# Will this change to a Trainium2 kernel pass its check?

The kernel runs 4 model parts in a row (falcon, t5enc, olmo, t5dec) on the 8 cores of one Trainium2 chip. It is written with Tile and Bass and kept as a source tree under src/, which a build step joins into one file. The check builds it, runs it in the instruction-level simulator with the race detector on, and compares the outputs with a reference. The source before the change passes.

## The change

~~~diff
--- a/src/olmo/final.py
+++ b/src/olmo/final.py
@@ -27,7 +27,7 @@
     x = s.tile("x_next", [P, D], key="mix_all0")
     s.ex.land(x)
     tokens_to_all(s.ex, "x_next", x[:], src)
-    s.ex.arrive("x_next")
+    s.ex.arrive("x_next", hold=True)
     s.prog.next_x = NextX([x[:]])
 def store_x(s):
     store_rows(s.tc, [(s.prog.outs[2][0:P, :], s.prog.next_x.rows[0])])
--- a/src/olmo/plan.py
+++ b/src/olmo/plan.py
@@ -19,7 +19,7 @@
     tot=6, keys=(0, 4), queries=(1, 7), sc=((2, 3), (6, 0)), pt=((4, 1), (4, 5)), mx=((2, 3), (6, 7)),
     x2=((0, 1, 2, 3), (4, 5, 6, 7)), y=(4, 5), gu=range(8),
     dn=(((0,), (1,), (2,), (3,)), ((5,), (6,), (7, 2), (5, 3))),
-    oss=(6, 0), ft=(7, 6), fo=(5, 1),
+    oss=(0, 0), ft=(1, 6), fo=(4, 1),
 )
 def plan():
     fixed, at = {name: int(at * KB) for name, at in SBUF.items()}, 180 * KB
--- a/src/olmo/stages.py
+++ b/src/olmo/stages.py
@@ -40,7 +40,7 @@
     s.y_own = [s.tile(f"y_own{i}", [P, YW], F32) for i in range(NT)]
     s.part_all0 = s.tile("part_all0", [P, N_CORES, CW])
     s.part_all1 = [s.tile(f"part_all1_{n}", [P, 512], key="part_all1", plus=n * KB) for n in range(4)]
-    s.ex.open(9, [*s.mix_all, *s.y_all, *s.y_own, s.part_all0, *s.part_all1])
+    s.ex.open(14, [*s.mix_all, *s.y_all, *s.y_own, s.part_all0, *s.part_all1])
 def queries_keys_values(s, load):
     start(s)
     s.ssq_all = s.tile("ssq_all", [4 * N_CORES, P], F32)
@@ -157,7 +157,7 @@
     finish_hidden(s, range(14, KD))
     for i in range(NT):
         s.ex.broadcast("part0", s.y_own[i][:], s.ys[i][:], TOKENS, group="parts")
-def down_and_rows(s, fill, load):
+def down_and_rows(s, fill, share, load):
     s.nc.scalar.preload_act_table_set("natural_log_exp_and_others")
     s.late = s.tile("late", [P, 4, CW], F32)
     part = lambda i, n: s.tile(f"part{i}_{n}", [P, 512], key="part", plus=(4 * i + n) * KB)
@@ -176,23 +176,24 @@
     for n in range(2):
         down(s, 1, n)
         send_part(n, "part1")
+    square_rows(s, add_partials(s), 0)
+    own_sums(s, 0)
+    own_rows(s, 0)
     down(s, 1, 2)
     send_part(2, "part1")
     s.ex.arrive("part1")
+    rows0 = s.tile("rows0", [P, CW])
+    norm_and_add(s, 0, rows0[:])
+    rows_to_all(s, rows0[:])
     for c in range(2):
         down(s, 1, 3, c)
         send_part(3, "part13", slice(c * CW, (c + 1) * CW))
     s.ex.arrive("part13")
-    square_rows(s, add_partials(s), 0)
-    own_sums(s, 0)
-    own_rows(s, 0)
-    rows0 = s.tile("rows0", [P, CW])
-    norm_and_add(s, 0, rows0[:])
     own_sums(s, 1)
-    rows_to_all(s, rows0[:])
-    load(s.prog.next_x.rows)
+    own_rows(s, 1)
+    share()
+    load()
     store_x(s)
-    own_rows(s, 1)
     fill("rows")
     s.slots = s.mix_all[1][:].rearrange("p r h t -> p r (h t)")
     s.prog.late_landing = [s.mix_all[1]]
--- a/src/schedule.py
+++ b/src/schedule.py
@@ -18,7 +18,7 @@
     ("olmo", olmo.output_projection, ("t5dec", t5dec.fill), ("t5enc", t5enc.stores)),
     ("t5dec", t5dec.early),
     ("olmo", olmo.hidden),
-    ("olmo", olmo.down_and_rows, ("t5dec", t5dec.fill), ("t5dec", t5dec.early_behind)),
+    ("olmo", olmo.down_and_rows, ("t5dec", t5dec.fill), ("t5dec", t5dec.share), ("t5dec", t5dec.early_behind)),
     ("t5dec", t5dec.early_rest),
     ("t5dec", t5dec.self_attention, ("olmo", olmo.last_sums), ("olmo", olmo.last_norm), ("olmo", olmo.last_rows)),
     ("t5dec", t5dec.cross),
--- a/src/t5dec/memory.py
+++ b/src/t5dec/memory.py
@@ -13,7 +13,9 @@
     for part, ps in enumerate(banks):
         split_copy(st.nc, memT[:, block(part, 8), :], ps, 5)
 def share_tiles(st, tiles):
-    moves = [(f"mem{n}", st.t[f"memT{n}"][:], st.t[f"memT{OWN_TILES + n}"][:]) for n in tiles]
+    theirs = [st.tile(f"memT{OWN_TILES + n}", [P, KD, P]) for n in tiles]
+    st.ex.land(*theirs)
+    moves = [(f"mem{n}", st.t[f"memT{n}"][:], there[:]) for n, there in zip(tiles, theirs)]
     st.ex.send(to_sibling(moves), "shared", forget=True)
     for n in tiles:
         st.ex.arrive(f"mem{n}")
--- a/src/t5dec/plan.py
+++ b/src/t5dec/plan.py
@@ -35,8 +35,7 @@
 def first_loads(st):
     return row(st, "g_a", D) + square(st, "wq") + square(st, "wk") + square(st, "wv")
 def next_loads(st):
-    gains = row(st, "g_c", CW) + row(st, "g_m", CW)
-    return square(st, "wcv") + gains + square(st, "wo") + square(st, "wcq")
+    return square(st, "wcv") + row(st, "g_c", CW) + row(st, "g_m", CW) + square(st, "wo")
 def ffn(st, n):
     slots = lambda src: by_rows(st.ins[src])[:, 4 * n : 4 * n + 4, :]
     return [st.filled(f"{name}{n}", [P, 4, FL], slots(src)) for name, src in (("wg", "w_gate"), ("wu", "w_up"))]
--- a/src/t5dec/project.py
+++ b/src/t5dec/project.py
@@ -21,7 +21,7 @@
             out=u[:, m, :], in0=ps[m][:], scalar=gain[:, m : m + 1], in1=resg[:, m, :], op0=ALU.mult, op1=ALU.add
         )
         send(m, u)
-        nc.vector.tensor_tensor(out=xT[:, m, :], in0=ps[m][:], in1=res[:, m, :], op=ALU.add)
+        st.projected = nc.vector.tensor_tensor(out=xT[:, m, :], in0=ps[m][:], in1=res[:, m, :], op=ALU.add)
         nc.scalar.activation(out=sq[:, m, :], in_=xT[:, m, :], func=ACTF.Square)
     return xT, sq
 def square_row(st, name, sq):
--- a/src/t5dec/stages.py
+++ b/src/t5dec/stages.py
@@ -35,8 +35,10 @@
     units(st, UNITS_EARLY[wait], wait if wait in UNIT_BANKS else "tail")
 def early(st):
     st.stream.load(first_loads(st), desc=DESC)
-def early_behind(st, gate):
-    st.stream.load(next_loads(st), gate=gate, desc=DESC)
+def share(st):
+    share_tiles(st, range(OWN_TILES))
+def early_behind(st):
+    st.stream.load(next_loads(st), gate=[st.t[f"memT{n}"][:] for n in range(OWN_TILES, RT)], desc=DESC)
 def early_rest(st):
     st.stream.load(ffn(st, 0), desc=DESC)
 def open_block(st):
@@ -46,9 +48,8 @@
     st.rows1, st.rows2 = (st.tile(name, [N_CORES, T], F32) for name in ("rows1", "rows2"))
     st.hid_all = st.tile("hid_all", [P, KF, T])
     st.outg = st.tile("outg", [P, N_CORES, CW])
-    theirs = [st.tile(f"memT{n}", [P, KD, P]) for n in range(OWN_TILES, RT)]
     st.arriving = [st.mix1_all, st.u1_all, st.rows1, st.mix2_all, st.u2_all, st.rows2, st.hid_all]
-    st.ex.open(23, [*st.arriving, *theirs, st.outg, *st.prog.late_landing])
+    st.ex.open(18, [*st.arriving, st.outg, *st.prog.late_landing])
 def flat(t):
     return t[:].rearrange("p k t -> p (k t)")
 def part(t, n):
@@ -73,8 +74,6 @@
     st.ex.settle_all()
     open_block(st)
     st.ex.exchange("mix1", flat(st.mix1_all), flat(mix1), SPREAD, group="mix1")
-    share_tiles(st, range(OWN_TILES))
-    st.stream.load(square(st, "wco"), gate=[st.mix1_all[:]], desc=DESC)
     norm()
     units(st, UNITS_B)
     send()
@@ -86,11 +85,11 @@
     x0g = gained_residual(st, "x0g", x0, g_c)
     parts = [(slice(0, T), lambda k: st.mix1_all[:, k, :])]
     st.x1, sq1 = project_residual(st, "o", "wo", parts, x0, x0g, g_c, send_u1)
+    st.stream.load(square(st, "wcq") + square(st, "wco"), after=st.projected, desc=DESC)
     units(st, UNITS_C[0])
     st.ex.exchange("q1", st.rows1[:], square_row(st, "o", sq1)[:], ROWS)
     st.x1g = gained_residual(st, "x1g", st.x1, g_m)
     units(st, UNITS_C[1])
-    st.ex.settle("shared")
 def cross(st):
     rest = ffn(st, 1) + ffn(st, 2) + ffn(st, 3) + w_down(st, DOWN_AHEAD)
     st.stream.load(rest, gate=[st.u1_all[:], st.rows1[:]], desc=DESC)
~~~

## Review

The diff reorders down_and_rows in src/olmo/stages.py, moves the memT sharing before the loads, and changes two open counts and three bank entries. What do lines 150 to 229 of that file issue, in which order, and which tiles and semaphores do those statements name?

~~~text
$ cat -n src/olmo/stages.py | sed -n '150,229p'
150	    for q, evac in enumerate((act, act, dve, dve)):
151	        y_part(s, 1, q, evac)
152	    gate_up(s, early, range(0, 2), slice(P, T))
153	    gate_up_open(s, late)
154	    gate_up(s, late, range(0, 2))
155	    gate_up(s, range(0, 8), range(2, 14))
156	    s.nc.scalar.preload_act_table_set("silu_and_others")
157	    finish_hidden(s, range(14, KD))
158	    for i in range(NT):
159	        s.ex.broadcast("part0", s.y_own[i][:], s.ys[i][:], TOKENS, group="parts")
160	def down_and_rows(s, fill, load):
161	    s.nc.scalar.preload_act_table_set("natural_log_exp_and_others")
162	    s.late = s.tile("late", [P, 4, CW], F32)
163	    part = lambda i, n: s.tile(f"part{i}_{n}", [P, 512], key="part", plus=(4 * i + n) * KB)
164	    s.part = [[part(i, n) for n in range(4)] for i in range(NT)]
165	    def send_part(n, name, cols=slice(0, 512)):
166	        s.ex.broadcast(name, s.part_all1[n][:, cols], s.part[1][n][:, cols], TOKENS_STACKED, group="parts")
167	    s.own_ss = {}
168	    down_late_last(s, 0, (0, 1, 2))
169	    for n in range(4):
170	        if n == 3:
171	            down(s, 0, n)
172	        for b in (2 * n, 2 * n + 1):
173	            src = s.part[0][n][:, (b - 2 * n) * CW : (b - 2 * n + 1) * CW]
174	            s.ex.broadcast("part0", s.part_all0[b::8, :, :], src, TOKENS_BY_SENDER, group="parts")
175	    s.ex.arrive("part0")
176	    for n in range(2):
177	        down(s, 1, n)
178	        send_part(n, "part1")
179	    down(s, 1, 2)
180	    send_part(2, "part1")
181	    s.ex.arrive("part1")
182	    for c in range(2):
183	        down(s, 1, 3, c)
184	        send_part(3, "part13", slice(c * CW, (c + 1) * CW))
185	    s.ex.arrive("part13")
186	    square_rows(s, add_partials(s), 0)
187	    own_sums(s, 0)
188	    own_rows(s, 0)
189	    rows0 = s.tile("rows0", [P, CW])
190	    norm_and_add(s, 0, rows0[:])
191	    own_sums(s, 1)
192	    rows_to_all(s, rows0[:])
193	    load(s.prog.next_x.rows)
194	    store_x(s)
195	    own_rows(s, 1)
196	    fill("rows")
197	    s.slots = s.mix_all[1][:].rearrange("p r h t -> p r (h t)")
198	    s.prog.late_landing = [s.mix_all[1]]
199	def last_sums(s):
200	    fo = s.bank("fo", [P, CW], n=1)
201	    for n in range(4):
202	        fold(s, fo, n)
203	    square_rows(s, fo[:], 1)
204	def last_norm(s):
205	    norm_and_add(s, 1, s.slots[:, 0, :])
206	def last_rows(s):
207	    rows_to_rank0(s, s.slots)
~~~

Lines 160 to 198 show the old order: arrive part0, part1, part13, then square_rows, own_sums 0, own_rows 0, norm_and_add, own_sums 1, rows_to_all, load, store_x, own_rows 1. The diff changes a function of src/olmo/final.py. Which tiles, banks and semaphores do these helpers use, and where does x_next arrive?

~~~text
$ cat -n src/olmo/final.py | sed -n '1,75p'
1	from src.common.config import ALU, CW, D, F32, N_CORES, P
2	from src.common.handover import NextX, store_rows, to_rank0, tokens_to_all
3	from src.common.norms import inv_root_act, square_sums
4	from src.common.pe import accumulate
5	from src.olmo.config import EPS, TOK
6	def add_partials(s):
7	    ps = s.bank("fo", [P, CW], n=0)
8	    accumulate(s.nc, ps[:], ((s.const.ident[:], s.part_all0[:, r, :]) for r in range(N_CORES)))
9	    return ps[:]
10	def fold(s, ps, n):
11	    for b in (2 * n, 2 * n + 1):
12	        rows = s.part_all1[n][:, (b - 2 * n) * CW : (b - 2 * n + 1) * CW]
13	        accumulate(s.nc, ps[:], [(s.fold[:, 8 - b : 8 - b + P], rows)], start=b == 0, stop=b == 7)
14	def square_rows(s, y, i):
15	    st = s.fs[i] = s.tile(f"fs{i}", [P, 2], F32)
16	    square_sums(s.nc, s.tile("junk", [P, CW])[:], y, st[:, 0:1])
17	    s.nc.vector.tensor_tensor(out=s.late[:, 2 + i, :], in0=y, in1=s.gm[:], op=ALU.mult)
18	def norm_and_add(s, i, out):
19	    st, t = s.fs[i], s.late[:, 2 + i, :]
20	    total = s.bank("ft", [P, 1], n=i)
21	    accumulate(s.nc, total[:], [(s.blk[:], st[:, 0:1])])
22	    inv_root_act(s.nc, st[:, 1:2], total[:], 1.0 / D, EPS)
23	    s.nc.vector.scalar_tensor_tensor(
24	        out=out, in0=t, scalar=st[:, 1:2], in1=s.late[:, i, :], op0=ALU.mult, op1=ALU.add
25	    )
26	def rows_to_all(s, src):
27	    x = s.tile("x_next", [P, D], key="mix_all0")
28	    s.ex.land(x)
29	    tokens_to_all(s.ex, "x_next", x[:], src)
30	    s.ex.arrive("x_next")
31	    s.prog.next_x = NextX([x[:]])
32	def store_x(s):
33	    store_rows(s.tc, [(s.prog.outs[2][0:P, :], s.prog.next_x.rows[0])])
34	def rows_to_rank0(s, slots):
35	    def stores(ranks):
36	        at = P + ranks[0] * TOK
37	        out = s.prog.outs[2][at : at + len(ranks) * TOK, :].rearrange("(r t) (b c) -> (t b) r c", t=TOK, b=8)
38	        return [(out, slots[:, ranks[0] : ranks[-1] + 1, :])]
39	    sets = {None: range(0, 1), "rows_near": range(1, 4), "rows_far": range(4, 8)}
40	    to_rank0(s.ex, sets, [(slots[:, 0, :], lambda rank: slots[:, rank, :])], own=False, stores=stores)
~~~

The diff passes hold to arrive, changes two open counts, calls land on the memT tiles and drops a settle of shared. Where are arrive, land, open, settle, settle_all and hold defined and called across src/, and which other places name memT or x_next?

~~~text
$ grep -rnE 'def (arrive|land|open|settle|settle_all|send|exchange|broadcast|bank|filled|load|tile)\b|hold|\.ex\.(open|settle|land|settle_all)\(|memT|x_next|next_x' src
src/common/arena.py:42:    def tile(self, plan, name, shape, dtype=BF16, key=None, plus=0, bufs=1):
src/common/arena.py:47:    def bank(self, name, index, shape, dtype=F32):
src/common/gated.py:2:    relay, name, done, count, depth, products, activate, multiply, scale=None, between=None, hold_gpsimd=0
src/common/gated.py:23:        if hold_gpsimd:
src/common/gated.py:24:            relay.wait(nc.gpsimd, "pe", hold_gpsimd)
src/common/stream.py:23:    def load(self, loads, *, depth=RING, desc=None, gate=(), after=None):
src/common/exchange.py:19:    def open(self, slots, landing, alternate=False):
src/common/exchange.py:33:    def land(self, *tiles):
src/common/exchange.py:48:    def broadcast(self, name, dst, src, pattern, group=None):
src/common/exchange.py:61:    def send(self, plan, group=None, then=None, engines=(ENG.Pool,), forget=False):
src/common/exchange.py:93:    def arrive(self, name, aps=None, hold=False):
src/common/exchange.py:97:            self.slot(name), counts[0], acquire=zones if aps is None else aps, block_collective=hold
src/common/exchange.py:104:    def exchange(self, name, dst, src, pattern, group=None):
src/common/exchange.py:107:    def settle(self, name):
src/common/exchange.py:123:    def settle_all(self):
src/common/program.py:15:        self.next_x = None
src/common/program.py:38:    def tile(self, name, shape, dtype=BF16, **how):
src/common/program.py:43:    def filled(self, name, shape, src, out=None, **how):
src/common/program.py:49:    def bank(self, name, shape, dtype=F32, n=()):
src/common/planner.py:79:                assert (opener, tag) in held, f"planner: {o.name} closes {opener.name}, which holds no bank"
src/common/planner.py:90:    def open(self):
src/common/planner.py:119:    def load(self, name, mbytes, loads, deps=(), prio=0, pace=None, lag=2.3, parts=False, after=None):
src/common/planner.py:123:    def send(self, name, emit, deps, prio, lag):
src/common/planner.py:125:    def exchange(self, name, plan, group, zones, deps, prio, lag):
src/common/planner.py:130:    def settle(self, name, group, sent, us, prio):
src/common/planner.py:132:        return self.op(name, {"pool": (0.1, self.scoped(name, lambda: self.ex.settle(group)))}, [a], prio)
src/t5dec/stages.py:49:    theirs = [st.tile(f"memT{n}", [P, KD, P]) for n in range(OWN_TILES, RT)]
src/t5dec/stages.py:51:    st.ex.open(23, [*st.arriving, *theirs, st.outg, *st.prog.late_landing])
src/t5dec/stages.py:57:    [st.x] = st.prog.next_x.rows
src/t5dec/stages.py:73:    st.ex.settle_all()
src/t5dec/stages.py:81:    st.ex.settle("mix1")
src/t5dec/stages.py:93:    st.ex.settle("shared")
src/t5dec/plan.py:7:    **{f"memT{n}": (164, 168, 172, 176, 148, 152, 156, 160)[n] for n in range(RT)},
src/t5dec/memory.py:10:    memT = st.tile(f"memT{n}", [P, KD, P])
src/t5dec/memory.py:14:        split_copy(st.nc, memT[:, block(part, 8), :], ps, 5)
src/t5dec/memory.py:16:    moves = [(f"mem{n}", st.t[f"memT{n}"][:], st.t[f"memT{OWN_TILES + n}"][:]) for n in tiles]
src/t5dec/memory.py:21:    return st.t[f"memT{j}"][:, k, :]
src/build.py:158:def load(name):
src/olmo/stages.py:25:    s.x, s.xown = s.prog.next_x.rows, s.prog.next_x.own
src/olmo/stages.py:37:    s.ex.settle_all()
(65 lines in all)
~~~

The grep placed open at line 19, land 33, send 61, arrive 93 and settle 107 of src/common/exchange.py, and final.py lines 6 to 31 gave the tiles fo, ft, late, fs, x_next at key mix_all0. How do slots, zones and pending sends work in src/common/exchange.py?

~~~text
$ cat -n src/common/exchange.py | sed -n '1,80p'
1	from contextlib import ExitStack
2	import concourse.bass as bass
3	from concourse import mybir
4	from src.common.config import CHIP, ENG, N_CORES
5	from src.common.routes import ARMS, address, mask_of, rank_of
6	BY_SENDER = dict(repeat="R p f -> S p R f")
7	ROWS = dict(repeat="R p f -> S (R p) f")
8	SPREAD = dict(repeat="R (i j) f -> S (R i) (j f)", sizes={"i": 16, "j": 8})
9	TOKENS = dict(rearrange="R (S t) c -> S (t R) c")
10	TOKENS_STACKED = dict(rearrange="R (S t) c -> S (R t) c")
11	TOKENS_BY_SENDER = dict(rearrange="R (S t) c -> S t R c")
12	OWN_SENDS = "own sends"
13	class Group:
14	    def __init__(self, slot):
15	        self.slot, self.due, self.sources = slot, dict.fromkeys(range(N_CORES), 0), {r: [] for r in range(N_CORES)}
16	class Exchange:
17	    def __init__(self, tc):
18	        self.tc, self.cc = tc, None
19	    def open(self, slots, landing, alternate=False):
20	        self.close()
21	        self.landing, self.block = [t[:] for t in landing], ExitStack()
22	        self.cc = self.block.enter_context(
23	            self.tc.collective(
24	                replica_groups=CHIP, sems=slots, shared_outs=self.landing, alternate_barrier_sems=alternate
25	            )
26	        )
27	        self.slots, self.owed, self.groups, self.sent = {}, {}, {}, {}
28	    def close(self):
29	        if self.cc is not None:
30	            assert len(self.slots) == len(self.cc.sems) and not self.owed, (len(self.slots), list(self.owed))
31	            self.block.close()
32	            self.cc = None
33	    def land(self, *tiles):
34	        self.landing.extend(t[:] for t in tiles)
35	    def slot(self, name):
36	        if name not in self.slots:
37	            assert len(self.slots) < len(self.cc.sems), f"{name}: the block has {len(self.slots)} semaphores"
38	            self.slots[name] = self.cc.sems[len(self.slots)]
39	        return self.slots[name]
40	    def _group(self, name):
41	        if name not in self.groups:
42	            self.groups[name] = Group(self.slot(("settled", name)))
43	        return self.groups[name]
44	    def _owe(self, name, rank, count, aps):
45	        counts, zones = self.owed.setdefault(name, (dict.fromkeys(range(N_CORES), 0), []))
46	        counts[rank] += count
47	        zones.extend(ap for ap in aps if not any(ap is one for one in zones))
48	    def broadcast(self, name, dst, src, pattern, group=None):
49	        one = group and self._group(group)
50	        count = self.cc.remote_dma_broadcast_einops(
51	            dst, src, remote_sem=self.slot(name), local_sem=one.slot if one else None, **pattern
52	        )
53	        trigger = self.cc.last_trigger.ins
54	        self.sent.setdefault(name, []).append(trigger)
55	        self.tc.add_to_no_dep_group(OWN_SENDS, trigger)
56	        for rank in range(N_CORES):
57	            self._owe(name, rank, count, [dst])
58	            if one:
59	                one.due[rank] += self.tc.nc.gpsimd.remote_dma_broadcast_local_sem_inc
60	                one.sources[rank].append(src)
61	    def send(self, plan, group=None, then=None, engines=(ENG.Pool,), forget=False):
62	        one, seen = group and self._group(group), set()
63	        steps = {rank: plan(rank) for rank in range(N_CORES)}
64	        for rank, sends in steps.items():
65	            for name, moves in sends:
66	                self.slot(name)
67	                for lanes, _, dsts in moves:
68	                    for to, dst in dsts:
69	                        self._owe(name, to, len(lanes), [dst])
70	        for arm in self.tc.SwitchCoreId(list(engines), n=ARMS):
71	            rank = rank_of(arm)
72	            for name, moves in steps[rank]:
73	                transfers, taken = [], 0
74	                for lanes, src, dsts in moves:
75	                    mask = mask_of(lanes)
76	                    assert not mask & taken, (name, rank, lanes)
77	                    taken |= mask
78	                    to = []
79	                    for core, dst in dsts:
80	                        rid, pnc = address(arm, core, mask)
~~~

The earlier grep put memT offsets at line 7 of src/t5dec/plan.py, and the diff moves memT4 to memT7 to an earlier land. Which tiles of src/t5dec/plan.py lie in bytes 148 to 180 KB?

~~~text
$ cat -n src/t5dec/plan.py | sed -n '1,70p'
1	from src.common.arena import Plan
2	from src.common.config import CW, D, KB, KD, P
3	from src.common.stream import by_rows, one_row
4	from src.t5dec.config import FL, RT
5	SBUF = {
6	    **{f"mem{n}": (76, 80, 84, 112)[n] for n in range(4)}, "wck": 8, "kT": 52, "v": 96, "squares": 100,
7	    **{f"memT{n}": (164, 168, 172, 176, 148, 152, 156, 160)[n] for n in range(RT)},
8	    "wq": 64, "wk": 72, "wv": 80, "wcq": 88, "wcv": 104, "wo": 112, "wco": 120,
9	    "g_a_row": 16, "g_c_row": 180, "g_m_row": 180.5,
10	    "wg0": 0, "wu0": 20, "wg1": 25, "wu1": 132, "wg2": 64, "wu2": 69, "wg3": 74, "wu3": 79,
11	    **{f"wd{n}": at for n, at in enumerate((8, 10.5, 13, 5, 104, 106.5, 109, 15.5))},
12	    "cs_p0": 84, "cs_p1": 86, "cs_p2": 88, "cs_p3": 90, "cs_pT0": 92, "cs_pT1": 94, "cs_pT2": 114, "cs_pT3": 116,
13	    **{f"{name}{n}": 164 + 0.5 * (3 * n + i) for n in range(5) for i, name in enumerate(("gs", "gl", "us"))},
14	}
15	BANKS = dict(
16	    g_a=5, hT=(4, 5), qsT=2, rsb1=5, ksT=3, ss=(2, 3), vs=2, ss_r=4, ss_p=5, ss_m=4,
17	    mem=((0, 1), (7, 4), (0, 1), (7, 4)), xs=5, g_c=5, g_m=4, o=(2, 3), o_row=4,
18	    qc=(2, 3), rs2=4, cs=((4, 6), (2, 4)), cs_p=((1, 6), (1, 2)), cs_m=(7, 3), cs_x=(0, 6), co=(2, 4), co_row=5,
19	    x2n=(0, 1), ff=(2, 4, 5, 6, 7), ff_up=3, rs3=0, rsb3=1, down=(0, 1),
20	)
21	UNIT_BANKS = {"mix": (7, 6), "y": (6,), "tail": (4, 3), "own": (0, 1), "cross": (0,)}
22	COPIED_BY_DVE = ("tail", "cross")
23	def plan():
24	    fixed = {name: int(at * KB) for name, at in SBUF.items()}
25	    small = [(137, 148), (181, 204.875), (31, 52), (56, 64)]
26	    return Plan(fixed, [(int(lo * KB), int(hi * KB)) for lo, hi in small], BANKS)
27	def square(st, name):
28	    return [st.filled(name, [P, KD, CW], by_rows(st.ins[name[0] + "_" + name[1:]]))]
29	def row(st, name, width):
30	    return [st.filled(f"{name}_row", [1, width], one_row(st.ins[name]))]
31	def mem(st, n):
32	    return [st.filled(f"mem{n}", [P, D], st.ins["mem"][P * n : P * n + P, :])]
33	def source_loads(st):
34	    return [one for n in range(4) for one in mem(st, n)]
35	def first_loads(st):
36	    return row(st, "g_a", D) + square(st, "wq") + square(st, "wk") + square(st, "wv")
37	def next_loads(st):
38	    gains = row(st, "g_c", CW) + row(st, "g_m", CW)
39	    return square(st, "wcv") + gains + square(st, "wo") + square(st, "wcq")
40	def ffn(st, n):
41	    slots = lambda src: by_rows(st.ins[src])[:, 4 * n : 4 * n + 4, :]
42	    return [st.filled(f"{name}{n}", [P, 4, FL], slots(src)) for name, src in (("wg", "w_gate"), ("wu", "w_up"))]
43	def w_down(st, parts):
44	    src = by_rows(st.ins["w_down"])
45	    return [st.filled(f"wd{n}", [P, 5, CW], src[:, 5 * n : 5 * n + 5, :]) for n in parts]
~~~

The diff changes oss, ft and fo in src/olmo/plan.py, and the offsets of the olmo program decide which bytes overlap with memT4 to memT7 and with x_next. Which offsets and bank numbers stand in src/olmo/plan.py?

~~~text
$ cat -n src/olmo/plan.py | sed -n '1,60p'
1	from src.common.arena import X_AT, Plan
2	from src.common.config import CW, D, KB, KD, P, block
3	from src.common.stream import Load, by_blocks, one_row
4	from src.olmo.config import E, F, LOAD_DEPTH
5	SBUF = dict(
6	    xT=0,
7	    w_q0=32, w_q1=36, w_k0=40, w_k1=44, w_v0=48, w_v1=52, ang4=56, comb=57,
8	    prob0=32, prob1=33, qh0=35, kh0=35.5, qh1=36, kh1=36.5, wo=56,
9	    x2T=32, hT=40, part=44, yn0=44, yn1=48, late=56,
10	    w_gate=64, w_up=96,
11	    **{f"{name}{i}": 88 + 4 * i + n for i in range(2) for n, name in enumerate(("ca_q", "sa_q", "ca_k", "sa_k"))},
12	    rot_a=120, rot_b=121, qr0=122, qr1=123, kr0=124, kr1=125,
13	    mix_all1=132, part_all0=136,
14	    wd0=0, wd1=140, wd2=148, wd3=156,
15	)
16	LANDING = dict(y_all0=4160, y_all1=4160, y_own0=544, y_own1=544, ssq_all=512, part_all1=4 * KB)
17	BANKS = dict(
18	    xt=(4, 5, 6, 7), q=(0, 2), k=(1, 3), v=(4, 5), ang=3, gb=(1, 2), gm=7, st=6,
19	    tot=6, keys=(0, 4), queries=(1, 7), sc=((2, 3), (6, 0)), pt=((4, 1), (4, 5)), mx=((2, 3), (6, 7)),
20	    x2=((0, 1, 2, 3), (4, 5, 6, 7)), y=(4, 5), gu=range(8),
21	    dn=(((0,), (1,), (2,), (3,)), ((5,), (6,), (7, 2), (5, 3))),
22	    oss=(6, 0), ft=(7, 6), fo=(5, 1),
23	)
24	def plan():
25	    fixed, at = {name: int(at * KB) for name, at in SBUF.items()}, 180 * KB
26	    fixed["mix_all0"] = X_AT["t5dec"]
27	    for name, size in LANDING.items():
28	        fixed[name], at = at, at + size
29	    return Plan(fixed, [(16 * KB, 20 * KB), (at, 204 * KB + 896), (20 * KB, 31 * KB)], BANKS)
30	def first_loads(s):
31	    ins = s.ins
32	    s.grow, s.gm8, s.ang4 = s.tile("grow", [1, 3, CW]), s.tile("gm8", [8, CW]), s.tile("ang4", [64, 2, 4, 64])
33	    loads = [Load(s.grow, one_row(ins[m]), s.grow[:, j, :]) for j, m in enumerate(("g_qn", "g_kn", "g_a2"))]
34	    loads.append(Load(s.gm8, ins["g_m2"].rearrange("(b c) -> b c", b=8)))
35	    angles = lambda m: ins[m].rearrange("(a b) e -> a b e", b=4)
36	    loads += [Load(s.ang4, angles(m), s.ang4[:, j, :, :]) for j, m in enumerate(("cos", "sin"))]
37	    s.w = {}
38	    for m in ("w_q", "w_k", "w_v"):
39	        src = ins[m].rearrange("(h p k) n -> h p k n", p=P, k=8)
40	        for h in range(2):
41	            loads.append(s.filled(f"{m}{h}", [P, 8, CW], src[h]))
42	            s.w |= {(m, 8 * h + k): loads[-1].tile[:, k, :] for k in range(8)}
43	    s.stream.load(loads, depth=LOAD_DEPTH)
44	def wo_load(s):
45	    wo = s.filled("wo", [P, KD, CW], s.ins["w_o"].rearrange("(h e) n -> e h n", e=E))
46	    s.wo = wo.tile
47	    return [wo]
48	def gate_up_loads(s, cuts):
49	    loads = []
50	    views = [s.ins[m].rearrange("(r p i) n -> p r i n", p=P, i=2) for m in ("w_gate", "w_up")]
51	    for lo, hi in zip(cuts, cuts[1:]):
52	        for j, key in enumerate(("w_gate", "w_up")):
53	            name, src = f"w{'gu'[j]}{lo}", views[j][:, lo:hi, :, :]
54	            loads.append(s.filled(name, [P, hi - lo, 2, F], src, key=key, plus=lo * 4 * F))
55	            t = loads[-1].tile
56	            for r in range(lo, hi):
57	                s.wgu[j, r], s.wgu_tile[j, r] = t[:, r - lo, :, :], t
58	    return loads
59	def down_loads(s):
60	    src = by_blocks(s.ins["w_down"])
~~~

src/t5dec/plan.py line 7 puts memT4 to memT7 at 148, 152, 156 and 160 KB, and src/olmo/plan.py line 14 puts wd2 at 148 and wd3 at 156, so a sibling's memT write could meet down reads of wd2 and wd3. Does the rest of send and arrive, from line 80, make the sender wait for anything on the receiver?

~~~text
$ cat -n src/common/exchange.py | sed -n '80,140p'
80	                        rid, pnc = address(arm, core, mask)
81	                        to.append(bass.Dst(dst, rid=rid, pnc=pnc, write_sem=self.slot(name).sem))
82	                    transfers.append(bass.RemoteDMATransfer(dma_engine_mask=mask, srcs=[src], dsts=to))
83	                    if one and rank not in seen:
84	                        one.sources[rank].append(src)
85	                sent = self.cc.remote_dma_fused(transfers, local_sem=one.slot if one else None)
86	                if forget:
87	                    self.tc.declare_no_dep(sent.ins, group=OWN_SENDS, reason="no bytes in common with them")
88	                if one and rank not in seen:
89	                    one.due[rank] += taken.bit_count()
90	            seen.add(rank)
91	            if then:
92	                then(rank)
93	    def arrive(self, name, aps=None, hold=False):
94	        counts, zones = self.owed.pop(name)
95	        assert len(set(counts.values())) == 1, (name, counts)
96	        return self.cc.wait_inc(
97	            self.slot(name), counts[0], acquire=zones if aps is None else aps, block_collective=hold
98	        )
99	    def arrive_at(self, rank, name, aps):
100	        return self.cc.wait_inc(self.slot(name), self.owed[name][0][rank], acquire=aps)
101	    def forget_owed(self, names):
102	        for name in names:
103	            self.owed.pop(name, None)
104	    def exchange(self, name, dst, src, pattern, group=None):
105	        self.broadcast(name, dst, src, pattern, group)
106	        return self.arrive(name)
107	    def settle(self, name):
108	        group = self.groups[name]
109	        due, group.due = group.due, dict.fromkeys(range(N_CORES), 0)
110	        sources, group.sources = group.sources, {r: [] for r in range(N_CORES)}
111	        if len(set(due.values())) == 1:
112	            every = []
113	            for ap in (ap for r in range(N_CORES) for ap in sources[r]):
114	                if not any(ap is one for one in every):
115	                    every.append(ap)
116	            self._settled(group, due[0], every)
117	        elif any(due.values()):
118	            for arm in self.tc.SwitchCoreId([ENG.Pool], n=ARMS):
119	                self._settled(group, due[rank_of(arm)], sources[rank_of(arm)])
120	    def _settled(self, group, count, sources):
121	        if count:
122	            self.cc.wait_inc(group.slot, count, acquire_for_writing=sources, block_collective=True)
123	    def settle_all(self):
124	        for name in self.groups:
125	            self.settle(name)
126	    def forget(self, name, inst):
127	        for trigger in self.sent[name]:
128	            every = mybir.DependencyQuery.ANY_SYNC
129	            self.tc.declare_no_dep(inst.ins, trigger, query=every, reason="the arrivals cover this core's own block")
130	        return inst
131	    def forget_all(self, inst):
132	        self.tc.declare_no_dep(inst.ins, group=OWN_SENDS, reason="the arrivals cover this core's own block")
133	        return inst
~~~

Lines 93 to 98 show that arrive passes hold on as block_collective; part13 has no hold, and with forget the send is passed to declare_no_dep for the group OWN_SENDS. The sibling's last read of wd2 and wd3 therefore decides. The down of src/olmo/stages.py is likely the one of src/olmo/ffn.py: which wd chunk does down(1, 2) read and which does down(1, 3, c)?

~~~text
$ cat -n src/olmo/ffn.py | sed -n '1,80p'
1	from src.common.config import ACTF, ALU, F32, KD, P, block
2	from src.common.gated import gated_section
3	from src.common.pe import accumulate
4	from src.olmo.config import FT, T
5	def gate_up_open(s, ms):
6	    for m in ms:
7	        s.gu[m] = s.bank("gu", [P, 2, T], n=m)
8	        s.gu_fresh.add(m)
9	def _gate_up_one(s, m, k, j, cols, start):
10	    pair = (s.wgu[j, k // 2][:, k % 2, block(m)], s.x2T[:, k, cols])
11	    return accumulate(s.nc, s.gu[m][:, j, cols], [pair], start=start, stop=k == KD - 1, skip_group_check=True)
12	def gate_up(s, ms, ks, cols=slice(0, T)):
13	    for k in ks:
14	        for m in ms:
15	            for j in range(2):
16	                _gate_up_one(s, m, k, j, cols, m in s.gu_fresh)
17	                s.gu_fresh.discard(m)
18	def finish_hidden(s, ks):
19	    nc = s.nc
20	    s.hT = [s.tile(f"hT{m}", [P, T], key="hT", plus=512 * m) for m in range(FT)]
21	    sg = [s.tile(f"sg{j}", [P, T], F32) for j in range(2)]
22	    weights = list({id(s.wgu_tile[j, k // 2]): s.wgu_tile[j, k // 2] for k in ks for j in range(2)}.values())
23	    done = {("pe", FT): [*weights, s.x2T], ("act", FT): []}
24	    done |= {("mul", m + 1): [s.hT[m], s.gu[m]] for m in range(FT)}
25	    done["mul", FT] += sg
26	    silu = lambda m: nc.scalar.activation(sg[m % 2][:], s.gu[m][:, 0, :], ACTF.Silu)
27	    multiply = lambda m: nc.vector.tensor_tensor(out=s.hT[m][:], in0=s.gu[m][:, 1, :], in1=sg[m % 2][:], op=ALU.mult)
28	    products = lambda m: [_gate_up_one(s, m, k, j, slice(0, T), False) for k in ks for j in range(2)][-1]
29	    gated_section(s.relay, "hidden", done, FT, 2, products, silu, multiply, hold_gpsimd=1)
30	def down(s, i, n, part=None):
31	    halves = len(s.plan.banks["dn"][i][n])
32	    w = 512 // halves
33	    for c in range(halves) if part is None else (part,):
34	        ps = s.bank("dn", [P, w], n=(i, n, c))
35	        down_sum(s, ps, i, n * 512 + c * w, range(FT))
36	        down_copy(s, ps, i, n, c)
37	def down_sum(s, ps, i, lo, ks):
38	    weight = lambda k: s.wd[k // 2][:, k % 2, lo : lo + ps.shape[1]]
39	    pairs = ((s.hT[k][:, block(i)], weight(k)) for k in ks)
40	    accumulate(s.nc, ps[:], pairs, start=ks[0] == 0, stop=ks[-1] == FT - 1)
41	def down_copy(s, ps, i, n, c=0):
42	    w = ps.shape[1]
43	    copy = s.nc.vector.tensor_copy if (n + c) % 2 and i == 0 else s.nc.scalar.copy
44	    copy(s.part[i][n][:, c * w : (c + 1) * w], ps[:])
45	def down_late_last(s, i, ns):
46	    ps = {n: s.bank("dn", [P, 512], n=(i, n, 0)) for n in ns}
47	    for ks in (range(0, 4), range(4, 6), range(6, FT)):
48	        for n in ns:
49	            down_sum(s, ps[n], i, n * 512, ks)
50	            if ks[-1] == FT - 1:
51	                down_copy(s, ps[n], i, n)
~~~

Lines 30 to 40 of src/olmo/ffn.py answer: every down call runs over range(FT), so wd[k // 2] covers each chunk, and down(1, 3, 1) is the last printed reader of wd2 and wd3. The part13 wait without block_collective decides next: where do the libraries define wait_inc, and which lines speak of block_collective?

~~~text
$ grep -rnE 'def wait_inc|block_collective|shared_outs|_collective_block|def remote_dma_fused' lib/concourse
(library or docs, not printed)
~~~

The grep pointed to lib/concourse/tile.py, where wait_inc starts at line 727, its text speaks of block_collective at lines 746 and 771, and data_deps_only stands at line 802; open_sends.py line 656 concerns waits too. What do lines 735 to 810 say a wait with and without block_collective executes, and which later sends it orders?

~~~text
$ cat -n lib/concourse/tile.py | sed -n '735,812p'
(library or docs, not printed)
~~~

Lines 735 to 782 of lib/concourse/tile.py say that a wait on one of the block's own semaphores executes on Pool with block_collective, and that without it the marker itself executes nothing; so part13's arrive is no executing Pool wait, while x_next's with hold is one. The same grep named line 656 of lib/concourse/open_sends.py: does that file refuse a send whose receiver has not provably released the bytes, and on which evidence?

~~~text
$ cat -n lib/concourse/open_sends.py | sed -n '600,679p'
(library or docs, not printed)
~~~

Lines 649 to 660 of lib/concourse/open_sends.py concern descriptor-ring resets under unsettled sends, not the receiver's reads, so the wd2 and wd3 hazard gets no cover there. The diff's share hunk sits in src/t5dec/stages.py: do lines 1 to 80 make memT0 to memT3 before the rows fill, and do they settle the shared group before the next open?

~~~text
$ cat -n src/t5dec/stages.py | sed -n '1,80p'
1	from src.common.config import ALU, CW, F32, KD, N_CORES, P
2	from src.common.exchange import ROWS, SPREAD
3	from src.common.handover import own_columns, to_rank0
4	from src.common.order import see
5	from src.common.pe import accumulate, project_T
6	from src.common.program import Layer
7	from src.t5dec.config import (
8	    DESC, DOWN_AHEAD, DOWN_BEHIND, HALF, KF, RT, S, T, UNITS_B, UNITS_C, UNITS_EARLY, WARM_K,
9	    WARM_MIX2, WARM_S, WARM_U2, WARM_V, half,
10	)
11	from src.t5dec.cross import cross_attention
12	from src.t5dec.ffn import down_matmuls, ffn_banks, ffn_hidden, ffn_matmuls
13	from src.t5dec.memory import OWN_TILES, share_tiles, units
14	from src.t5dec.plan import UNIT_BANKS, ffn, first_loads, next_loads, plan, source_loads, square, w_down
15	from src.t5dec.project import gained_residual, project_residual, residual_by_token, square_row
16	from src.t5dec.selfatt import (
17	    act_copy, broadcast_tokens, dve_scaled, self_mix, self_probT, self_qk, self_scores, self_softmax, self_v,
18	    token_inv_rms, x_scales, x_squares, x_transposed,
19	)
20	class CrossDecoder(Layer):
21	    def __init__(self, prog):
22	        super().__init__(prog, "t5dec", plan())
23	        self.banks_of = {name: self.banks(order) for name, order in UNIT_BANKS.items()}
24	    def sum(self, out, pairs, **how):
25	        accumulate(self.nc, out, pairs, then=self.ex.forget_all, **how)
26	    def project(self, out, weight, x, **how):
27	        project_T(self.nc, out, weight, x, then=self.ex.forget_all, **how)
28	def early_source(st, gate):
29	    st.stream.load(source_loads(st), gate=gate, desc=DESC)
30	def early_weight(st):
31	    st.stream.load(square(st, "wck"), desc=DESC)
32	def fill(st, wait):
33	    if wait == "mix":
34	        st.tile("kT", [P, 2, S])
35	    units(st, UNITS_EARLY[wait], wait if wait in UNIT_BANKS else "tail")
36	def early(st):
37	    st.stream.load(first_loads(st), desc=DESC)
38	def early_behind(st, gate):
39	    st.stream.load(next_loads(st), gate=gate, desc=DESC)
40	def early_rest(st):
41	    st.stream.load(ffn(st, 0), desc=DESC)
42	def open_block(st):
43	    names = ("mix1_all", "u1_all", "u2_all")
44	    st.mix1_all, st.u1_all, st.u2_all = (st.tile(name, [P, KD, T]) for name in names)
45	    st.mix2_all = st.tile("mix2_all", [P, 2, KD, HALF])
46	    st.rows1, st.rows2 = (st.tile(name, [N_CORES, T], F32) for name in ("rows1", "rows2"))
47	    st.hid_all = st.tile("hid_all", [P, KF, T])
48	    st.outg = st.tile("outg", [P, N_CORES, CW])
49	    theirs = [st.tile(f"memT{n}", [P, KD, P]) for n in range(OWN_TILES, RT)]
50	    st.arriving = [st.mix1_all, st.u1_all, st.rows1, st.mix2_all, st.u2_all, st.rows2, st.hid_all]
51	    st.ex.open(23, [*st.arriving, *theirs, st.outg, *st.prog.late_landing])
52	def flat(t):
53	    return t[:].rearrange("p k t -> p (k t)")
54	def part(t, n):
55	    return flat(t)[:, 1024 * n : 1024 * n + 1024]
56	def self_attention(st, finish, norm, send):
57	    [st.x] = st.prog.next_x.rows
58	    own_columns(st.nc.gpsimd, st.tile("xs", [P, CW])[:], st.x, st.prog.pid(st.nc.gpsimd))
59	    st.tile("v", [P, RT, CW])
60	    ssq = x_squares(st)
61	    x_transposed(st)
62	    self_qk(st, "qsT", "wq", act_copy(st))
63	    x_scales(st, ssq)
64	    self_qk(st, "ksT", "wk", dve_scaled(st))
65	    st.keep_warm(WARM_K, 0)
66	    scores = self_scores(st)
67	    prob, sums = self_softmax(st, scores)
68	    finish()
69	    st.keep_warm(WARM_S, 0)
70	    pT, rq = self_v(st, lambda: self_probT(st, prob, sums))
71	    st.keep_warm(WARM_V, 0)
72	    mix1 = self_mix(st, pT, rq)
73	    st.ex.settle_all()
74	    open_block(st)
75	    st.ex.exchange("mix1", flat(st.mix1_all), flat(mix1), SPREAD, group="mix1")
76	    share_tiles(st, range(OWN_TILES))
77	    st.stream.load(square(st, "wco"), gate=[st.mix1_all[:]], desc=DESC)
78	    norm()
79	    units(st, UNITS_B)
80	    send()
~~~

Lines 73 to 75 of src/t5dec/stages.py settle all groups before the new block, and the counts move by four mem slots plus one shared slot (9+5=14, 23-5=18). They did not show the contents of UNITS_EARLY, so whether memT0 to memT3 precede the rows fill stays open. Does the check report a race on wd2 or wd3 against a sibling's memT write?

## Verdict

1. The change sends memT0 to memT3 inside the olmo block, after down(1, 3, c); rows_to_all, with its hold on x_next, now precedes down(1, 3, c).
2. The receiver's memT4 to memT7 lie at 148 to 164 KB (src/t5dec/plan.py:7); wd2 lies at 148 and wd3 at 156 (src/olmo/plan.py:14). src/olmo/ffn.py:35 runs each down over range(FT), so down(1, 3, 1) still reads both chunks.
3. Before, open_block listed those tiles in its open (src/t5dec/stages.py:49-51), after settle_all, with the blocks' handover likely ordering the cores.
4. Now land only extends a list (src/common/exchange.py:33-34). Of the arrivals that the changed down_and_rows announces before share(), x_next's alone has a hold; part13's arrive has no hold, and lib/concourse/tile.py:745-749 says such a marker executes nothing.
5. A sibling's x_next is traced before its down(1, 3, c), so its arrival does not show that wd2 and wd3 are released. The sender's own down proves nothing about the sibling. This weighs most and likely fires: a remote write against PE reads.
6. Slots: four mem plus one shared settle, 9+5=14 and 23-5=18; closed. The hold makes no printed cycle: x_next needs part0, not part13.
7. Open: UNITS_EARLY contents, stream.load's after, the own_sums and own_rows bodies with bank 0, and ring resets under the send's branch. Each weighs less.

Forecast: data race.

## The check

~~~text
tile_stack_falcon_t5_olmo_t5dec_b.py: 50 modules, 3269 lines
E   concourse.bass_interp.WorkerRaceCondition: Worker process crashed during simulation: 1 (exit code 1), 3 (exit code 1), 4 (exit code 1), 6 (exit code 1), 7 (exit code 1), 8 (exit code 1)
E   Worker 1 raised bass_rust.RaceCondition: Multi-core race on memT4_20503: prior op issued by core 0, current op issued by core 1 (detected on core 0)
E   WRITE(memT4_20503) without proper synchronization with prior op READ(wd2_19872) which is core 0 PE instruction #10367, but this WRITE is only synchronized with core 0 PE instructions through #10357.
E   Prior Instruction I-20478 :  PE Matmult out=[dt.float32@dn_b5_20473_set:[[256, 128], [1, 256]]] in=[dt.bfloat16@wd2_19872_set+1536:[[4096, 128], [1, 256]], dt.bfloat16@hT4_20249_set+128:[[256, 128], [1, 128]]] start_tensor_calc=False stop_tensor_calc=False tile_size=(128, 128) tile_position=(0, 0) ldweights=False  layer=timed_kernel/olmo_stages__down_and_rows
E   Current Instruction I-20528 :  PL RemoteDMAHostgenTriggerAnt wait:S[monotonic_255]>=R[Pool_monotonic_255_cnt] out=[dt.bfloat16@memT4_20503_set:[[2048, 128], [1, 2048]]] in=[dt.bfloat16@memT0_19240_set:[[2048, 128], [1, 2048]]] local_sem_update=SyncUpdate(sync_type='semaphore', id=134, ant_name='collective_9_88', update_mode='sem-add-imm', update_value=16, update_reg=None) dma_engine_masks=[65535] alu_ops=[0] n_srcs=[1] n_dsts=[1] dst_core_ids=[4] dst_routing_ids=[0] dst_write_sems=[135] dst_write_sem_names=['collective_10_88'] src_core_ids=[256] src_read_sems=[256] src_read_sem_names=['']  layer=timed_kernel/olmo_stages__down_and_rows
E   Prior READ AP: PhysicalAccessPattern(ap=[[4096, 128], [1, 256]], offset=1536, dtype=dt.bfloat16, dynamic_ap_info=None, memref='wd2_19872', memsetref='wd2_19872_set', shape_register=None, bass_ap=None)
E   Current WRITE AP: PhysicalAccessPattern(ap=[[2048, 128], [1, 2048]], offset=0, dtype=dt.bfloat16, dynamic_ap_info=None, memref='memT4_20503', memsetref='memT4_20503_set', shape_register=None, bass_ap=None)
E   Shadow view of prior READ:1525
E   Shadow view of current WRITE:2809
E   Prior Instruction Traceback:
E     File "test_sim_stack_falcon_t5_olmo_t5dec_b.py", line 1161, in test_tile_stack_falcon_t5_olmo_t5dec_b
E       _rtest()
E     File "test_sim_stack_falcon_t5_olmo_t5dec_b.py", line 867, in test_tile_stack_falcon_t5_olmo_t5dec_b
E       _ret = tile_stack_falcon_t5_olmo_t5dec_b_kernel(tc, ins, outs)
E     File "src/main.py:10, in tile_stack_falcon_t5_olmo_t5dec_b_kernel
E       schedule__run_layers(tc, ins, outs)
E     File "src/schedule.py:32, in schedule__run_layers
E       stage(layers[name], *(schedule__partial(work, layers[guest]) for guest, work in guests))
E     File "src/olmo/stages.py:189, in olmo_stages__down_and_rows
E       olmo_ffn__down(s, 1, 3, c)
E     File "src/olmo/ffn.py:35, in olmo_ffn__down
E       olmo_ffn__down_sum(s, ps, i, n * 512 + c * w, range(olmo_config__FT))
E     File "src/olmo/ffn.py:40, in olmo_ffn__down_sum
E       common_pe__accumulate(s.nc, ps[:], pairs, start=ks[0] == 0, stop=ks[-1] == olmo_config__FT - 1)
E     File "src/common/pe.py:5, in common_pe__accumulate
E       last = nc.tensor.matmul(
E   Current Instruction Traceback:
E     File "test_sim_stack_falcon_t5_olmo_t5dec_b.py", line 1161, in test_tile_stack_falcon_t5_olmo_t5dec_b
E       _rtest()
E     File "test_sim_stack_falcon_t5_olmo_t5dec_b.py", line 867, in test_tile_stack_falcon_t5_olmo_t5dec_b
E       _ret = tile_stack_falcon_t5_olmo_t5dec_b_kernel(tc, ins, outs)
E     File "src/main.py:10, in tile_stack_falcon_t5_olmo_t5dec_b_kernel
E       schedule__run_layers(tc, ins, outs)
E     File "src/schedule.py:32, in schedule__run_layers
E       stage(layers[name], *(schedule__partial(work, layers[guest]) for guest, work in guests))
E     File "src/olmo/stages.py:194, in olmo_stages__down_and_rows
E       share()
E     File "src/t5dec/stages.py:39, in t5dec_stages__share
E       t5dec_memory__share_tiles(st, range(t5dec_memory__OWN_TILES))
E     File "src/t5dec/memory.py:19, in t5dec_memory__share_tiles
...
E       send = self.tc.nc.gpsimd.remote_dma_fused(
E     File "concourse/bass.py", line 778, in checked
E   (The other workers' errors are in this exception's `raised`, and on stderr.)
1 failed
~~~

## Finding the cause

The check answered yes: core 1's write of memT4 meets core 0's read of wd2 in the matmul of down(1, 3, c), traced at src/olmo/stages.py:189. Which races do the other crashed workers report in the whole log, and is any of them on a tile other than memT and wd?

~~~text
$ grep -rnE 'RaceCondition|SemaphoreRace|without proper synchronization|Deadlock|deadlock' check.log
35:bass_rust.RaceCondition: Multi-core race on memT4_20503: prior op issued by core 5, current op issued by core 4 (detected on core 5)
105:bass_rust.RaceCondition: Multi-core race on memT4_20503: prior op issued by core 0, current op issued by core 1 (detected on core 0)
175:bass_rust.RaceCondition: Multi-core race on memT4_20503: prior op issued by core 7, current op issued by core 6 (detected on core 7)
245:bass_rust.RaceCondition: Multi-core race on memT4_20503: prior op issued by core 3, current op issued by core 2 (detected on core 3)
315:bass_rust.RaceCondition: Multi-core race on memT4_20503: prior op issued by core 6, current op issued by core 7 (detected on core 6)
385:bass_rust.RaceCondition: Multi-core race on memT4_20503: prior op issued by core 2, current op issued by core 3 (detected on core 2)
453:E   concourse.bass_interp.WorkerRaceCondition: Worker process crashed during simulation: 1 (exit code 1), 3 (exit code 1), 4 (exit code 1), 6 (exit code 1), 7 (exit code 1), 8 (exit code 1)
454:E   Worker 1 raised bass_rust.RaceCondition: Multi-core race on memT4_20503: prior op issued by core 0, current op issued by core 1 (detected on core 0)
455:E   WRITE(memT4_20503) without proper synchronization with prior op READ(wd2_19872) which is core 0 PE instruction #10367, but this WRITE is only synchronized with core 0 PE instructions through #10357.
~~~

The printed lines show six workers with a race on memT4 and no other written tile; the read tile, wd2, is named there for worker 1. A hold on part13 would put this block's later sends behind all arrivals of both halves. Where are own_sums and own_rows defined, and on which lines does part13 appear?

~~~text
$ grep -rnE 'def (own_sums|own_rows|tokens_to_all|to_sibling|load)\b|part13|\"x_next\"|X_AT|part_all1|after=|hold=' src
src/common/handover.py:10:def tokens_to_all(ex, name, x, src, group=None):
src/common/arena.py:6:X_AT = {"t5enc": 32 * KB, "olmo": 140 * KB, "olmo own": 31 * KB, "t5dec": 128 * KB}
src/common/stream.py:23:    def load(self, loads, *, depth=RING, desc=None, gate=(), after=None):
src/common/routes.py:40:def to_sibling(moves):
src/common/exchange.py:93:    def arrive(self, name, aps=None, hold=False):
src/common/planner.py:112:    def chain(self, name, scope, tag, steps, prio, after=None):
src/common/planner.py:119:    def load(self, name, mbytes, loads, deps=(), prio=0, pace=None, lag=2.3, parts=False, after=None):
src/common/planner.py:120:        how = lambda: dict(after=after()) if after else {}
src/t5dec/stages.py:88:    st.stream.load(square(st, "wcq") + square(st, "wco"), after=st.projected, desc=DESC)
src/t5dec/stages.py:105:    st.stream.load(w_down(st, DOWN_BEHIND), after=st.copied, desc=DESC)
src/build.py:158:def load(name):
src/olmo/stages.py:42:    s.part_all1 = [s.tile(f"part_all1_{n}", [P, 512], key="part_all1", plus=n * KB) for n in range(4)]
src/olmo/stages.py:43:    s.ex.open(14, [*s.mix_all, *s.y_all, *s.y_own, s.part_all0, *s.part_all1])
src/olmo/stages.py:166:        s.ex.broadcast(name, s.part_all1[n][:, cols], s.part[1][n][:, cols], TOKENS_STACKED, group="parts")
src/olmo/stages.py:190:        send_part(3, "part13", slice(c * CW, (c + 1) * CW))
src/olmo/stages.py:191:    s.ex.arrive("part13")
src/olmo/final.py:12:        rows = s.part_all1[n][:, (b - 2 * n) * CW : (b - 2 * n + 1) * CW]
src/olmo/final.py:27:    x = s.tile("x_next", [P, D], key="mix_all0")
src/olmo/final.py:29:    tokens_to_all(s.ex, "x_next", x[:], src)
src/olmo/final.py:30:    s.ex.arrive("x_next", hold=True)
src/olmo/plan.py:1:from src.common.arena import X_AT, Plan
src/olmo/plan.py:16:LANDING = dict(y_all0=4160, y_all1=4160, y_own0=544, y_own1=544, ssq_all=512, part_all1=4 * KB)
src/olmo/plan.py:26:    fixed["mix_all0"] = X_AT["t5dec"]
src/olmo/oproj.py:42:def own_sums(s, i):
src/olmo/oproj.py:45:def own_rows(s, i):
src/falcon/plan.py:1:from src.common.arena import X_AT, Plan
src/falcon/plan.py:18:    return Plan({**fixed, "rows": X_AT["t5enc"]}, [(189 * KB, 204 * KB)])
src/falcon/qkv.py:15:            late = {} if part == 0 else dict(deps=[k.share_queued], after=lambda: k.share_sent)
src/falcon/qkv.py:23:def plan_kq(k, n, name, rhs, cols, deps, prio, after=None):
src/falcon/qkv.py:61:def plan_v(k, b, lhs, deps, prio, after=None, bank="acc"):
src/falcon/qkv.py:88:    def project(b, at, after=None):
src/falcon/qkv.py:100:    plan_alibi(k, after=turned)
src/falcon/qkv.py:101:    project(0, at, after=k.keep_warm_op("warm_q", 16, [turned], 0.6))
src/falcon/qkv.py:102:    at = ln.normalize(1, (("pv", "dve"), ("pv", "act")), after=turned)
src/falcon/ln1.py:15:def plan_ln1_block(k, tag, x, loaded, prio, chunks=KD, after=None):
src/falcon/ln1.py:96:    def normalize(self, b, ways, after=None):
src/falcon/ln1.py:97:        xn, normed = plan_ln1_block(self.k, b, self.x[b], self.loaded[b], b, after=after)
src/falcon/ln1.py:102:        xn, normed = plan_ln1_block(k, tag, self.x[tag], self.loaded[tag], prio, chunks=n, after=after)
src/t5enc/stages.py:127:        "H": lambda i: e.ex.arrive(f"mix{i}", hold=True),
src/t5enc/stages.py:159:            e.ex.arrive(f"xy{NT - 1}", hold=True)
(45 lines in all)
~~~

The grep places own_sums at line 42 and own_rows at line 45 of src/olmo/oproj.py, both traced behind part13's arrive for index 1, and shows part13 at two source lines. Do their bodies issue any send that a held part13 wait would delay, and what do they read?

~~~text
$ cat -n src/olmo/oproj.py | sed -n '30,65p'
30	    v.tensor_reduce(out=st[:, 0:1], in_=ya[:, :, YC:YW], axis=AX.XY, op=ALU.add)
31	    inv_root_act(s.nc, st[:, 1:2], st[:, 0:1], 1.0 / D, EPS)
32	    yn = s.yn[i] = s.tile(f"yn{i}", [P, N_CORES, CW])
33	    for q in range(4):
34	        rr = slice(2 * q, 2 * q + 2)
35	        y = ya[:, rr, 0:YC].bitcast(BF16)
36	        v.tensor_scalar(out=yn[:, rr, :], in0=y, scalar1=st[:, 1:2], scalar2=None, op0=ALU.mult)
37	def y_part(s, i, q, evac):
38	    ps = s.x2ps[i, q]
39	    blocks = _columns(q, lambda r, h: s.yn[i][:, r, h:CW:2])
40	    turns(s.nc, ((ps[:, j, :], block) for j, block in enumerate(blocks)), s.const.ident[:], start=False)
41	    evac(s.x2T[:, 4 * q : 4 * q + 4, i * P : (i + 1) * P], ps[:])
42	def own_sums(s, i):
43	    ps = s.own_ss[i] = s.bank("oss", [P, 1], n=i)
44	    accumulate(s.nc, ps[:], ((s.blk[:], s.y_own[i][:, c : c + 1]) for c in range(YC, YW)))
45	def own_rows(s, i):
46	    yo = s.y_own[i]
47	    ss = s.tile(f"oss{i}", [P, 1], F32)
48	    inv_root_act(s.nc, ss[:], s.own_ss[i][:], 1.0 / D, EPS)
49	    s.nc.vector.scalar_tensor_tensor(
50	        out=s.late[:, i, :], in0=yo[:, 0:YC].bitcast(BF16), scalar=ss[:], in1=s.xown[:, i, :], op0=ALU.mult, op1=ALU.add
51	    )
~~~

own_sums and own_rows, lines 42 to 51 of src/olmo/oproj.py, issue no send; y_own and xown are among what they read, and own_rows writes late, so a held part13 wait delays no send of theirs. part13 is sent at line 190 inside the loop, each half after its own down(1, 3, c). Does an executing wait on it order the sibling's last wd2 and wd3 reads before the memT writes?

The race detector names core 1's RemoteDMA write of memT4 against core 0's PE read of wd2 in down(1, 3, c) at src/olmo/stages.py:189; wd2 and memT4 both start at 148 KB. Across cores the write is synchronized through PE instruction 10357, while the read is 10367. The change moved norm_and_add and rows_to_all ahead of down(1, 3, c) and put the hold on x_next, whose arrival says nothing of the sibling's later matmuls. part13 is broadcast after each of those halves is copied out, and its arrival would prove the release, but its arrive at line 191 has no hold, so the share send is not held by it on Pool.

~~~diff
--- a/src/olmo/stages.py
+++ b/src/olmo/stages.py
@@ -188,7 +188,7 @@
     for c in range(2):
         down(s, 1, 3, c)
         send_part(3, "part13", slice(c * CW, (c + 1) * CW))
-    s.ex.arrive("part13")
+    s.ex.arrive("part13", hold=True)
     own_sums(s, 1)
     own_rows(s, 1)
     share()
~~~

With the held part13 wait, each core's Pool issues share only after both halves from all ranks have arrived, so every wd2 and wd3 read in down precedes the sibling's memT writes. The race on memT4 should go, no deadlock should follow because both part13 sends stand ahead of the held wait and x_next does not need part13, and the check likely passes.

~~~text
tile_stack_falcon_t5_olmo_t5dec_b.py: 50 modules, 3269 lines
Relative error of output 0 in the simulator: 4.741e-03
Relative error of output 1 in the simulator: 6.352e-03
Relative error of output 2 in the simulator: 7.200e-03
Relative error of output 3 in the simulator: 8.164e-03
1 passed
~~~

## Why

In src/olmo/stages.py the change put share() behind down(1, 3, c). It sends into the sibling's memT4 to memT7 at 148 to 164 KB, where wd2 and wd3 start at 148 and 156. The hold sat on x_next, which rows_to_all sends before down(1, 3, c) in the source, so its arrival did not prove those reads over; part13's arrive had no hold. RaceCondition named core 1's memT4 write against core 0's wd2 read, PE instruction 10367, synchronized only through 10357. With hold=True on part13's arrive as the sole edit, the check passed. No run isolates the reordering of rows_to_all.

Here the memT write raced behind x_next's held arrival, and passed behind part13's held arrival, sent from those matmuls' copied results, or, before the change, in a later block whose open listed memT4 to memT7.

Read before the verdict: src/olmo/stages.py:150-229, src/olmo/final.py:1-75, src/common/exchange.py:1-80, src/t5dec/plan.py:1-70, src/olmo/plan.py:1-60, src/common/exchange.py:80-140, src/olmo/ffn.py:1-80, lib/concourse/tile.py:735-812, lib/concourse/open_sends.py:600-679, src/t5dec/stages.py:1-80.
